# Will this change to a Trainium2 kernel pass its check?

The kernel runs 3 model parts in a row (falcon, hunyuan, whisper) on the 8 cores of one Trainium2 chip. It is written with Tile and Bass and kept as a source tree under src/, which a build step joins into one file. The check builds it, runs it in the instruction-level simulator with the race detector on, and compares the outputs with a reference. The source before the change passes.

## The change

~~~diff
--- a/src/common/order.py
+++ b/src/common/order.py
@@ -8,8 +8,15 @@
             waiting[0](waiting[1])
         waiting = second, result
     waiting[0](waiting[1])
-def pe_order(env):
-    return env.tc.manual_schedule(engines={PE_})
+def run_all(steps):
+    for _ in steps:
+        pass
+def weave(main, filler):
+    for _ in main:
+        next(filler, None)
+    run_all(filler)
+def pe_order(env, *more):
+    return env.tc.manual_schedule(engines={PE_, *more})
 @contextmanager
 def behind_loads(env, tile):
     gate = env.nc.sync.dma_start(out=_scratch(env)[0:1, :], in_=_few(tile))
--- a/src/falcon/mlp.py
+++ b/src/falcon/mlp.py
@@ -15,12 +15,12 @@
 def up(env):
     kept = env.kept
     h2T, w, cols = kept["f.h2T"], kept["f.w_up"], kept["f.cols"]
-    hid = env.tile("f.hid", [128, C.FT, 2, 128], BF)
+    hid = kept["f.hid"] = env.tile("f.hid", [128, C.FT, 2, 128], BF)
     for m in range(C.FT):
         ps = env.bank("f.up", [128, 2, 128], F32)
         accumulate(env, ps[:], [(w[m // 2][:, k, 128 * (m % 2) : 128 * (m % 2) + 128], h2T[:, :, k, :]) for k in range(C.KT)])
         env.nc.scalar.activation(out=hid[:, m, :, :], in_=ps[:], func=ACT.Gelu_apprx_tanh, bias=cols["b_up"][:, m : m + 1])
-    kept["f.hid"] = hid
+        yield
 def down(env, n, parts=((0, C.FT),)):
     nc, kept = env.nc, env.kept
     hid, w, x2 = kept["f.hid"], kept[f"f.w_down{n}"], kept["f.x2"]
--- a/src/falcon/out.py
+++ b/src/falcon/out.py
@@ -38,6 +38,7 @@
         center_scale(env, xn[:, side], x2[:, side], mv, 128)
         for k in range(4 * c, 4 * c + 4):
             to_columns(env, "f.tr2", h2T[:, 0, k, :], [xn[:, 128 * k : 128 * k + 128]], cols["g_m"][:, k : k + 1], cols["b_m"][:, k : k + 1], on_act=k % 2)
+        yield
     swap_with_pair(env, h2T[:, 1, :, :], h2T[:, 0, :, :])
     kept["f.h2T"] = h2T
 
--- a/src/falcon/plan.py
+++ b/src/falcon/plan.py
@@ -42,7 +42,7 @@
     Bank("f.row", 1),
     Bank("f.mt", 1),
     *(Bank(f"f.o{c}", c) for c in range(4)),
-    Bank("f.tr2", 4, bufs=2),
+    Bank("f.tr2", 0, bufs=4),
     Bank("f.up", 0, bufs=4),
     Bank("f.dn0", 0, banks=4),
     Bank("f.dn1", 4, banks=2),
--- a/src/hunyuan/attn.py
+++ b/src/hunyuan/attn.py
@@ -3,43 +3,55 @@
 from src.common.transpose import leave
 from src.common.types import BF, F32
 from src.hunyuan import config as C
+from src.hunyuan.qkv import SENT
 CUTS = ((0, 512), (512, C.T))
 Q = C.T // 2
 QT = Q // 128
+UNITS = [(h, half) for h in range(C.MINE) for half in range(2)]
 def run(env):
-    mixT = env.tile("h.mixT", [C.HD, 8, C.MINE, C.N], BF)
-    for h in range(C.MINE):
-        mix = env.tile("h.mix", [128, C.QT, C.HD], BF)
-        for half in range(2):
-            _unit(env, h, half, mix[:, QT * half : QT * half + QT, :])
-        pt = env.bank("h.mt", [C.HD, C.T], BF)
-        for i in range(C.QT):
-            env.nc.tensor.transpose(out=pt[:, 128 * i : 128 * i + 128], in_=mix[:, i, :], identity=env.consts.ident[:])
-        leave(env, mixT[:, :, h, :], pt[:].rearrange("p (s t) -> p s t", s=8), on_act=True)
-    mixG = env.tile("h.mixG", [C.HD, 8, C.MINE, C.N], BF)
-    flat = lambda t: t[:].rearrange("p s h t -> p s (h t)")
-    all_to_all(env, flat(mixG), flat(mixT), "R p S f -> S p R f")
-    env.kept["h.mixG"] = mixG
-def _unit(env, h, half, mix):
-    nc = env.nc
-    q, k, v = env.kept["h.q"][h], env.kept["h.k"][h], env.kept["h.v"]
-    first = Q * half
-    mz = env.kept["h.mz"].next()
+    mixT = env.kept["h.mixT"]
+    state = [dict() for _ in UNITS]
+    order = "s0 s1 w0 s2 v0 w1 s3 v1 m0 w2 v2 w3 v3 m1"
+    steps = {"s": _scores, "w": _weights, "v": _values}
+    for step in order.split():
+        n = int(step[1])
+        if step[0] == "m":
+            _turn(env, n, mixT)
+        else:
+            steps[step[0]](env, *UNITS[n], state[n])
+    flat = lambda t: t.rearrange("p s h t -> p s (h t)")
+    all_to_all(env, flat(env.kept["h.mixG"][0:SENT]), flat(mixT[:]), "R p S f -> S p R f")
+def _scores(env, h, half, unit):
+    q, k = env.kept["h.q"][h], env.kept["h.k"][h]
+    mz = unit["mz"] = env.kept["h.mz"].next()
     for i in range(QT):
-        at = first + 128 * i
+        at = Q * half + 128 * i
         ps = env.bank("h.sA", [128, C.T], F32)
         for a, b in CUTS:
-            nc.tensor.matmul(ps[:, a:b], lhsT=q[:, at : at + 128], rhs=k[:, a:b], start=True, stop=True)
+            env.nc.tensor.matmul(ps[:, a:b], lhsT=q[:, at : at + 128], rhs=k[:, a:b], start=True, stop=True)
         softmax.neg_max(env, mz[:, i, C.ROW_MAX : C.ROW_MAX + 1], ps[:])
-    softmax.rows_of(env, "h.row", mz, QT, 128, C.ROW_MAX, q[C.ROW_MAX : C.AUG, first : first + Q], on_act=True)
-    p = env.tile("h.p", [C.N, 8, Q], BF)
+def _weights(env, h, half, unit):
+    q, k = env.kept["h.q"][h], env.kept["h.k"][h]
+    side = slice(Q * half, Q * half + Q)
+    softmax.rows_of(env, "h.row", unit["mz"], QT, 128, C.ROW_MAX, q[C.ROW_MAX : C.AUG, side])
+    p = unit["p"] = env.tile("h.p", [C.N, 8, Q], BF)
     for j in range(8):
         ps = env.bank("h.sC", [C.N, Q], F32)
-        nc.tensor.matmul(ps[:], lhsT=k[:, C.N * j : C.N * j + C.N], rhs=q[:, first : first + Q], start=True, stop=True)
+        env.nc.tensor.matmul(ps[:], lhsT=k[:, C.N * j : C.N * j + C.N], rhs=q[:, side], start=True, stop=True)
         softmax.exp(env, p[:, j, :], ps[:])
+def _values(env, h, half, unit):
+    p, v = unit["p"], env.kept["h.v"]
+    if half == 0:
+        env.kept[f"h.mix{h}"] = env.tile("h.mix", [128, C.QT, C.HD], BF)
     po = env.bank("h.pv", [128, QT, C.HD + 1], F32)
     for i in range(QT):
         for j in range(8):
-            nc.tensor.matmul(po[:, i, :], lhsT=p[:, j, 128 * i : 128 * i + 128], rhs=v[:, j, h, :], start=j == 0, stop=j == 7)
-    softmax.divide(env, mix, po[:], env.tile("h.rec", [128, 4], F32))
+            env.nc.tensor.matmul(po[:, i, :], lhsT=p[:, j, 128 * i : 128 * i + 128], rhs=v[:, j, h, :], start=j == 0, stop=j == 7)
+    mix = env.kept[f"h.mix{h}"]
+    softmax.divide(env, mix[:, QT * half : QT * half + QT, :], po[:], env.tile("h.rec", [128, 4], F32))
+def _turn(env, h, mixT):
+    pt = env.bank("h.mt", [C.HD, C.T], BF)
+    for i in range(C.QT):
+        env.nc.tensor.transpose(out=pt[:, 128 * i : 128 * i + 128], in_=env.kept[f"h.mix{h}"][:, i, :], identity=env.consts.ident[:])
+    leave(env, mixT[0 : C.HD, :, h, :], pt[:].rearrange("p (s t) -> p s t", s=8), on_act=True)
 
--- a/src/hunyuan/mem.py
+++ b/src/hunyuan/mem.py
@@ -8,33 +8,39 @@
     for i, n in enumerate(("ck", "cv")):
         env.stream.fill(t[:, i, :, :], env.ins[f"hunyuan_w_{n}"].rearrange("(k p) c -> p k c", p=128))
     env.kept["h.w_ckv"] = t
+    mem = env.kept["h.mem"] = env.tile("h.mem", [128, 2, C.MD], BF)
+    env.stream.fill(mem[:], env.ins["hunyuan_mem"].rearrange("(t p) d -> p t d", p=128))
+def turn(env):
+    nc = env.nc
+    mem = env.kept.pop("h.mem")
+    memT = env.kept["h.memT"] = env.tile("h.memT", [128, C.MK, C.MEM], BF)
+    for k in range(0, C.MK, 4):
+        ps = env.bank("h.mtr", [128, 4, C.MEM], BF)
+        for i in range(4):
+            for t in range(2):
+                nc.tensor.transpose(out=ps[:, i, 128 * t : 128 * t + 128], in_=mem[:, t, 128 * (k + i) : 128 * (k + i) + 128], identity=env.consts.ident[:])
+        leave(env, memT[:, k : k + 4, :], ps[:], on_act=True)
 def run(env):
     nc, kept = env.nc, env.kept
-    w = kept["h.w_ckv"]
-    mems = []
-    for t in range(2):
-        mems.append(env.tile("h.mem", [128, C.MD], BF))
-        env.stream.fill(mems[t][:], env.ins["hunyuan_mem"][128 * t : 128 * t + 128, :])
-    memT = env.tile("h.memT", [128, C.MK, C.MEM], BF)
-    for k in range(C.MK):
-        to_columns(env, "h.mtr", memT[:, k, :], [m[:, 128 * k : 128 * k + 128] for m in mems], on_act=k % 2)
+    w, memT = kept["h.w_ckv"], kept["h.memT"]
     ck = env.tile("h.ck", [128, C.MINE, C.MEM], BF)
     nc.gpsimd.memset(ck[64:128], 0.0)
     nc.gpsimd.memset(ck[C.ROW_MAX : C.AUG], 1.0)
     cv = env.tile("h.cv", [128, 2, C.MINE, C.HD + 1], BF)
     nc.gpsimd.memset(cv[:, :, :, C.HD : C.HD + 1], 1.0)
+    normed = []
     for t in range(2):
-        side = slice(128 * t, 128 * t + 128)
         ps = env.bank("h.ckv", [128, 2, C.MINE, C.HD], F32)
-        out = ps[:].rearrange("p i h d -> p i (h d)")
+        out = ps[:].rearrange("p i h d -> p (i h d)")
         bias, row = env.rows.pair("h.ckv", 128, slice(0, 2 * C.COLS))
         nc.tensor.matmul(out, lhsT=bias, rhs=row, start=True, stop=False)
         for k in range(C.MK):
-            nc.tensor.matmul(out, lhsT=memT[:, k, side], rhs=w[:, :, k, :], start=False, stop=k == C.MK - 1)
+            nc.tensor.matmul(out, lhsT=memT[:, k, 128 * t : 128 * t + 128], rhs=w[:, :, k, :], start=False, stop=k == C.MK - 1)
         leave(env, cv[:, t, :, 0 : C.HD], ps[:, 1, :, :], on_act=True)
-        k_ = head_rms(env, "h.rms", ps[:, 0, :, :], C.EPS)
-        for h in range(C.MINE):
-            to_columns(env, "h.ctr", ck[0 : C.HD, h, side], [k_[:, h, :]], scale=kept["h.gain"][:, 1:2])
+        normed.append(head_rms(env, "h.rms", ps[:, 0, :, :], C.EPS))
+    yield
+    for h in range(C.MINE):
+        to_columns(env, "h.ctr", ck[0 : C.HD, h, :], [k_[:, h, :] for k_ in normed], scale=kept["h.gain"][:, 1:2])
     ckG = env.tile("h.ckG", [128, 8, C.MINE, C.MEM], BF)
     cvG = env.tile("h.cvG", [128, 8, 2, C.MINE * (C.HD + 1)], BF)
     all_gather(env, ckG[:].rearrange("p r h k -> p r (h k)"), ck[:].rearrange("p h k -> p (h k)"), "R p f -> S p R f")
--- a/src/hunyuan/mod.py
+++ b/src/hunyuan/mod.py
@@ -16,13 +16,13 @@
     nc.vector.tensor_tensor(out=silu[:], in0=th[:], in1=cond, op=ALU.mult)
     bias = env.tile("h.bmod", [1, C.MOD], BF)
     env.stream.fill(bias[:], env.ins["hunyuan_b_mod"].rearrange("(a d) -> a d", a=1))
-    ps = env.bank("h.mod", [1, 3, 512], F32)
     row = env.tile("h.modrow", [1, C.MOD], F32)
     for i, w in enumerate(kept["h.w_mod"]):
         cols = slice(PART * i, PART * i + PART)
-        pairs = [(silu[:, k : k + 1], w[:, k, :]) for k in range(C.KT)]
-        accumulate(env, ps[:, i, 0:PART], pairs)
-        nc.vector.tensor_tensor(out=row[:, cols], in0=ps[:, i, 0:PART], in1=bias[:, cols], op=ALU.add)
+        ps = env.bank("h.mod", [1, PART], F32)
+        accumulate(env, ps[:], [(silu[:, k : k + 1], w[:, k, :]) for k in range(C.KT)])
+        nc.vector.tensor_tensor(out=row[:, cols], in0=ps[:], in1=bias[:, cols], op=ALU.add)
+        yield
     whole = nc.dram_tensor("h_mod", [8, C.MOD], F32)
     all_gather(env, whole[:, :].rearrange("(p r) f -> p r f", p=1), row[:], "R p f -> S p R f")
     kept["h.modwhole"] = whole
@@ -32,6 +32,9 @@
     rows = kept["h.modrows"] = env.tile("h.modrows", [4 * C.KT, 128], F32)
     for i, j in enumerate((0, 1, 3, 4)):
         env.stream.fill(rows[C.KT * i : C.KT * i + C.KT, :], flat[C.D * j : C.D * j + C.D].rearrange("(k p) -> k p", p=128))
+def gates(env):
+    nc, kept = env.nc, env.kept
+    flat = kept["h.modwhole"][:, :].flatten()
     for key, j in (("h.m2", 2), ("h.m5", 5)):
         gate = kept[key] = env.tile(key, [C.N, C.D], F32)
         src = flat[C.D * j : C.D * j + C.D].rearrange("(a d) -> a d", a=1)
--- a/src/hunyuan/out.py
+++ b/src/hunyuan/out.py
@@ -10,9 +10,17 @@
 QUAD = 4 * C.HD
 SLOTS = [(k, min(2, C.KT - k)) for k in range(0, C.KT, 2)]
 def load_o(env):
-    w = env.ins["hunyuan_w_o"]
-    rows = lambda r: w[C.COLS * r : C.COLS * r + C.COLS, :].rearrange("(h p) c -> p h c", p=C.HD)
-    env.kept["h.w_o"] = [env.stream.load(rows(r), [C.HD, C.MINE, C.D]) for r in range(8)]
+    w, fill = env.ins["hunyuan_w_o"], env.stream.fill
+    env.kept["h.w_o"] = []
+    for r in range(8):
+        slot = env.stream.slot([128, C.MINE, C.D])
+        for h in range(C.MINE):
+            first = C.HD * (C.MINE * r + h)
+            rows = min(128, C.D - first)
+            fill(slot[0:rows, h, :], w[first : first + rows, :])
+            if rows < 128:
+                fill(slot[rows:128, h, :], w[0 : 128 - rows, :])
+        env.kept["h.w_o"].append(slot)
 def load_square(env, name):
     w = env.ins[f"hunyuan_w_{name}"]
     env.kept[f"h.w_{name}"] = [env.stream.load(w[128 * k : 128 * (k + n), :].rearrange("(j p) c -> p j c", p=128), [128, n, C.D]) for k, n in SLOTS]
--- a/src/hunyuan/plan.py
+++ b/src/hunyuan/plan.py
@@ -10,10 +10,10 @@
     Buf("h.modrow", 4224, "f.norm2", "f.up"),
     Buf("h.modrows", 512, "f.up", "f.down"),
     Buf("h.modcols", 192, "f.up", "h.norm2"),
-    Buf("h.m2", 4 * C.D, "f.up", "h.out"),
-    Buf("h.m5", 4 * C.D, "f.up", "h.end"),
-    Buf("h.mem", 2048, "f.norm2", "f.norm2", bufs=2),
-    Buf("h.memT", 4096, "f.norm2", "f.norm2"),
+    Buf("h.m2", 4 * C.D, "h.attn", "h.out"),
+    Buf("h.m5", 4 * C.D, "h.attn", "h.end"),
+    Buf("h.mem", 4096, "f.out", "f.out"),
+    Buf("h.memT", 4096, "f.out", "f.norm2"),
     Buf("h.ck", 1024, "f.norm2", "f.up"),
     Buf("h.cv", 712, "f.norm2", "f.up"),
     Buf("h.ckG", 8192, "f.out", "h.cross"),
@@ -35,7 +35,7 @@
     Buf("h.p", 8 * C.T, "h.attn", "h.attn", bufs=3),
     Buf("h.rec", 32, "h.attn", "h.cross", bufs=2),
     Buf("h.mix", C.QT * C.HD * 2, "h.attn", "h.attn", bufs=2),
-    Buf("h.mixT", 8 * C.MINE * C.N * 2, "h.attn", "h.out"),
+    Buf("h.mixT", 8 * C.MINE * C.N * 2, "h.norm", "h.out"),
     Buf("h.mixG", 8 * C.MINE * C.N * 2, "h.norm", "h.out"),
     Buf("h.x1", 4 * C.D, "h.out", "h.co"),
     Buf("h.x1b", 2 * C.D, "h.out", "h.cq"),
@@ -55,10 +55,10 @@
 ]
 BANKS = [
     Bank("h.vps", 0),
-    Bank("h.mod", 0, banks=3),
-    Bank("h.mtr", 0, bufs=2),
-    Bank("h.ckv", 1, bufs=1),
-    Bank("h.ctr", 0),
+    Bank("h.mod", 4, bufs=2),
+    Bank("h.mtr", 6, bufs=2),
+    Bank("h.ckv", 6, bufs=2),
+    Bank("h.ctr", 6, bufs=2),
     Bank("h.tr", 0, bufs=2),
     Bank("h.qk", 2, bufs=2),
     Bank("h.vv", 4, bufs=2),
--- a/src/hunyuan/qkv.py
+++ b/src/hunyuan/qkv.py
@@ -10,6 +10,7 @@
     for i, n in enumerate("qk"):
         env.stream.fill(qk[:, i, :, :], split(n))
     env.kept["h.w_qk"], env.kept["h.w_v"] = qk, env.stream.load(split("v"), [128, C.KT, C.COLS])
+SENT = 96
 def operands(env):
     nc = env.nc
     q = [env.tile(f"h.q{h}", [128, C.T], BF) for h in range(C.MINE)]
@@ -18,6 +19,10 @@
         nc.gpsimd.memset(q[h][64:128, :], 0.0)
         nc.gpsimd.memset(k[h][64:128, :], 0.0)
         nc.gpsimd.memset(k[h][C.ROW_MAX : C.AUG, :], 1.0)
+    mixG = env.kept["h.mixG"] = env.tile("h.mixG", [128, 8, C.MINE, C.N], BF)
+    nc.gpsimd.memset(mixG[SENT:128], 0.0)
+    mixT = env.kept["h.mixT"] = env.tile("h.mixT", [SENT, 8, C.MINE, C.N], BF)
+    nc.gpsimd.memset(mixT[64:SENT], 0.0)
     v = env.tile("h.v", [C.N, 8, C.MINE, C.HD + 1], BF)
     nc.gpsimd.memset(v[:, :, :, C.HD : C.HD + 1], 1.0)
     env.kept |= {"h.q": q, "h.k": k, "h.v": v, "h.mz": MaxColumns(env, "h.mz", [128, 3, C.AUG], 3)}
--- a/src/schedule.py
+++ b/src/schedule.py
@@ -1,8 +1,9 @@
 from src.common import biasrows, consts, stream
 from src.common.arena import Arena
 from src.common.biasrows import BiasRows
-from src.common.order import behind_loads, behind_sends, pe_order
+from src.common.order import behind_loads, behind_sends, pe_order, run_all, weave
 from src.common.stream import Stream
+from src.common.types import DVE_
 from src.falcon import attn as f_attn
 from src.falcon import finish as f_finish
 from src.falcon import mlp as f_mlp
@@ -62,8 +63,8 @@
     f_qkv.queries_keys(env, 1, 0, 512)
     f_qkv.queries_keys(env, 1, 512, 512)
     f_attn.pair(env, 1)
+    h_mem.load(env)
     h_mod.load(env)
-    h_mem.load(env)
     w_prepare.run(env)
     w_mem.load(env)
     w_mem.begin(env)
@@ -71,17 +72,24 @@
     h_prepare.run(env)
     with pe_order(env):
         f_out.first_half(env)
+        h_mem.turn(env)
         f_out.run(env)
-        h_mod.run(env)
-        f_out.norm(env)
-        h_mem.run(env)
+        mod = h_mod.run(env)
+        next(mod)
+        weave(f_out.norm(env), mod)
+        mem = h_mem.run(env)
+        next(mem)
         with behind_loads(env, env.kept["f.h2T"][:, 1, :, :]):
             f_mlp.load_up(env, range(4, 16))
             f_mlp.load_down(env, 0)
-        f_mlp.up(env)
+        up = f_mlp.up(env)
+        for _ in range(4):
+            next(up)
+        run_all(mem)
+        run_all(up)
         h_mod.fetch(env)
         f_mlp.load_down(env, 1)
-        _all(f_mlp.down(env, 0))
+        run_all(f_mlp.down(env, 0))
         f_mlp.load_down(env, 2)
         for i in (0, 1):
             w_mem.fetch(env, i)
@@ -91,56 +99,55 @@
         f_mlp.finish(env, 0)
         h_norm.add(env, 0)
         h_norm.add(env, 1)
-        _all(f_mlp.down(env, 1))
+        run_all(f_mlp.down(env, 1))
         h_qkv.load(env)
-        last_pass = f_mlp.down(env, 2, ((0, 10), (10, 32)))
+        last_pass = f_mlp.down(env, 2, ((0, 12), (12, 32)))
         next(last_pass)
         f_mlp.finish(env, 1)
         h_norm.add(env, 2)
         h_norm.run(env)
-        _all(last_pass)
+        run_all(last_pass)
         f_mlp.finish(env, 2)
         for i in (0, 1):
+            w_mem.fetch(env, i + 2)
             w_mem.piece(env, i)
         with behind_sends(env, env.kept["h.hG"]):
             f_finish.run(env)
         with behind_loads(env, env.kept["h.hG"]):
-            for i in (2, 3):
-                w_mem.fetch(env, i)
             h_out.load_o(env)
         h_qkv.run(env)
-    with behind_loads(env, env.kept["h.q"][0]):
-        f_finish.store(env)
-    h_out.load_square(env, "cq")
-    h_cross.operands(env)
-    h_attn.run(env)
-    with pe_order(env):
-        for i in (2, 3):
-            w_mem.piece(env, i)
-            w_mem.fetch(env, i + 2)
+        with behind_loads(env, env.kept["h.q"][0]):
+            f_finish.store(env)
+            h_out.load_square(env, "cq")
+        h_mod.gates(env)
+        h_cross.operands(env)
+        h_attn.run(env)
+        w_mem.fetch(env, 4)
+        w_mem.piece(env, 2)
         h_out.load_square(env, "co")
         h_out.run(env)
         h_mlp.load_up(env, range(0, 4))
-        w_mem.piece(env, 4)
+        w_mem.fetch(env, 5)
+        w_mem.piece(env, 3)
         h_out.cross_q(env)
         h_cross.run(env)
+        w_mem.piece(env, 4)
         h_out.cross_out(env)
         w_mem.piece(env, 5)
         h_out.norm2(env)
         with behind_loads(env, env.kept["h.h2T"][:, 1, :, :]):
             h_mlp.load_up(env, range(4, 12))
+            w_attn.load_self(env)
             h_mlp.load_down(env)
+            w_out.load(env)
+            w_attn.load_cross(env)
+            w_mlp.load(env)
+        w_attn.operands(env)
         h_mlp.up(env)
-    w_attn.operands(env)
-    w_attn.load_self(env)
-    w_out.load(env)
-    w_attn.load_cross(env)
-    w_mlp.load(env)
-    for i in h_mlp.down(env):
-        w_layer.take(env, i)
-        h_finish.send(env, i)
+    with pe_order(env, DVE_):
+        for i in h_mlp.down(env):
+            w_layer.take(env, i)
+            h_finish.send(env, i)
+        w_layer.begin(env)
     w_layer.run(env)
-def _all(steps):
-    for _ in steps:
-        pass
 
--- a/src/whisper/attn.py
+++ b/src/whisper/attn.py
@@ -5,9 +5,9 @@
 from src.whisper import config as C
 from src.whisper.mem import load_heads
 def load_self(env):
-    env.kept["w.w_qk"], env.kept["w.w_v"] = load_heads(env, "q", "k"), load_heads(env, "v")
+    env.kept["w.w_qk"], env.kept["w.w_v"] = load_heads(env, "w.wqk", "q", "k"), load_heads(env, "w.wv", "v")
 def load_cross(env):
-    env.kept["w.w_cq"] = load_heads(env, "cq")
+    env.kept["w.w_cq"] = load_heads(env, "w.wcq", "cq")
 def _heads_T(env, name, x, count):
     ps = env.bank("w.qT", [C.HD, count, C.N], BF)
     for h in range(count):
--- a/src/whisper/layer.py
+++ b/src/whisper/layer.py
@@ -11,15 +11,15 @@
     x = env.kept.setdefault("w.x", [])
     x.append(env.tile(f"w.part_x{i}", [C.N, b - a], BF))
     from_rank0(env, x[i][:], env.kept["h.y1"][i][:, 0 : b - a])
-def _joined(env):
-    x = env.tile("w.x", [C.N, C.D], BF)
+def begin(env):
+    x = env.kept["w.xall"] = env.tile("w.x", [C.N, C.D], BF)
     stats = RowStats(env, "w.ln", C.N, len(CUTS))
     for i, (a, b) in enumerate(CUTS):
         env.nc.vector.tensor_copy(out=x[:, a:b], in_=env.kept["w.x"][i][:])
         stats.add(i, x[:, a:b])
-    return x, stats.finish(C.EPS)
+    env.kept["w.mv"] = stats.finish(C.EPS)
 def run(env):
-    x, mv = _joined(env)
+    x, mv = env.kept["w.xall"], env.kept["w.mv"]
     mixG = attn.self_attention(env, out.norm(env, x[:], "a", mv))
     x1 = env.tile("w.x1", [C.N, C.D], F32)
     out.project(env, mixG, 0, x[:], x1[:])
--- a/src/whisper/mem.py
+++ b/src/whisper/mem.py
@@ -1,20 +1,19 @@
 import concourse.bass as bass
+from src.common.order import run_all, weave
 from src.common.transpose import leave
 from src.common.types import BF, F32
 from src.whisper import config as C
 from src.whisper.prepare import first_column
-def load_heads(env, *names):
-    t = env.stream.slot([128, len(names), C.KT, C.COLS])
+def load_heads(env, buf, *names):
+    t = env.tile(buf, [128, len(names), C.KT, C.COLS], BF)
     at = first_column(env.nc.sync)
     for i, n in enumerate(names):
         env.stream.fill(t[:, i, :, :], env.ins[f"whisper_w_{n}"].rearrange("(k p) c -> p k c", p=128)[:, :, bass.ds(at, C.COLS)])
     return t
 ITEM = 256
+PIECES = C.MEM // ITEM
 def load(env):
-    w = env.kept["w.w_ckv"] = env.tile("w.wckv", [128, 2, C.KT, C.COLS], BF)
-    at = first_column(env.nc.sync)
-    for i, n in enumerate(("ck", "cv")):
-        env.stream.fill(w[:, i, :, :], env.ins[f"whisper_w_{n}"].rearrange("(k p) c -> p k c", p=128)[:, :, bass.ds(at, C.COLS)])
+    env.kept["w.w_ckv"] = load_heads(env, "w.wckv", "ck", "cv")
 def begin(env):
     nc = env.nc
     ck = env.kept["w.ck"] = env.tile("w.ck", [128, C.MINE, C.MEM], BF)
@@ -26,21 +25,31 @@
     mem = env.kept[f"w.mem{i}"] = env.tile("w.mem", [128, 2, C.D], BF)
     env.stream.fill(mem[:], env.ins["whisper_mem"][ITEM * i : ITEM * i + ITEM, :].rearrange("(t p) d -> p t d", p=128))
 def piece(env, i):
-    nc, kept = env.nc, env.kept
-    mem, w, cols, cv = kept.pop(f"w.mem{i}"), kept["w.w_ckv"], kept["w.cols"], kept["w.cv"]
-    memT = env.tile("w.memT", [128, C.KT, ITEM], BF)
+    if i == 0:
+        run_all(_turn(env, 0))
+    weave(_multiply(env, i), _turn(env, i + 1) if i + 1 < PIECES else iter(()))
+def _turn(env, i):
+    nc = env.nc
+    mem = env.kept.pop(f"w.mem{i}")
+    memT = env.kept[f"w.memT{i}"] = env.tile("w.memT", [128, C.KT, ITEM], BF)
     for k in range(0, C.KT, 2):
         ps = env.bank("w.mtr", [128, 2, ITEM], BF)
         for j in range(2):
             for t in range(2):
                 nc.tensor.transpose(out=ps[:, j, 128 * t : 128 * t + 128], in_=mem[:, t, 128 * (k + j) : 128 * (k + j) + 128], identity=env.consts.ident[:])
         leave(env, memT[:, k : k + 2, :], ps[:], on_act=True)
+        yield
+def _multiply(env, i):
+    nc, kept = env.nc, env.kept
+    memT, w, cols, cv = kept.pop(f"w.memT{i}"), kept["w.w_ckv"], kept["w.cols"], kept["w.cv"]
     frames = slice(ITEM * i, ITEM * i + ITEM)
     for heads, width, bias in (((0, 1), 128, "b_ck"), ((2,), 64, "b_ck2")):
         ps = env.bank("w.mm", [width, ITEM], F32)
         first = C.HD * heads[0]
         for k in range(C.KT):
             nc.tensor.matmul(ps[:], lhsT=w[:, 0, k, first : first + width], rhs=memT[:, k, :], start=k == 0, stop=k == C.KT - 1)
+            if k % 5 == 4:
+                yield
         for j, h in enumerate(heads):
             side = slice(64 * j, 64 * j + 64)
             leave(env, kept["w.ck"][0 : C.HD, h, frames], ps[side, :], bias=cols[bias][side, 0:1], on_act=True)
@@ -52,4 +61,5 @@
         for k in range(C.KT):
             nc.tensor.matmul(out, lhsT=memT[:, k, 128 * t : 128 * t + 128], rhs=w[:, 1, k, :], start=False, stop=k == C.KT - 1)
         leave(env, cv[:, 2 * i + t, :, 0 : C.HD], pv[:], on_act=True)
+        yield
 
--- a/src/whisper/mlp.py
+++ b/src/whisper/mlp.py
@@ -3,9 +3,10 @@
 from src.whisper import config as C
 from src.whisper.out import blocks
 def load(env):
-    up, down = env.ins["whisper_w_up"], env.ins["whisper_w_down"]
-    env.kept["w.w_up"] = [env.stream.load(up[640 * i : 640 * i + 640, :].rearrange("(k p) c -> p k c", p=128), [128, 5, C.FF_CORE]) for i in range(2)]
-    env.kept["w.w_down"] = [env.stream.load(down[128 * a : 128 * b, :].rearrange("(k p) c -> p k c", p=128), [128, b - a, C.D]) for a, b in ((0, 3), (3, 5))]
+    up = env.kept["w.w_up"] = env.tile("w.wup", [128, C.KT, C.FF_CORE], BF)
+    env.stream.fill(up[:], env.ins["whisper_w_up"].rearrange("(k p) c -> p k c", p=128))
+    down = env.kept["w.w_down"] = env.tile("w.wdown", [128, C.FT, C.D], BF)
+    env.stream.fill(down[:], env.ins["whisper_w_down"].rearrange("(k p) c -> p k c", p=128))
 def run(env, hT, x2):
     nc, kept = env.nc, env.kept
     ps = env.bank("w.up", [C.N, C.FF_CORE], F32)
@@ -13,7 +14,7 @@
         bias, row = env.rows.pair("w.up", C.N, c)
         nc.tensor.matmul(ps[:, c], lhsT=bias, rhs=row, start=True, stop=False)
         for k in range(C.KT):
-            nc.tensor.matmul(ps[:, c], lhsT=hT[:, k, :], rhs=kept["w.w_up"][k // 5][:, k % 5, c], start=False, stop=k == C.KT - 1)
+            nc.tensor.matmul(ps[:, c], lhsT=hT[:, k, :], rhs=kept["w.w_up"][:, k, c], start=False, stop=k == C.KT - 1)
     hid = env.tile("w.hid", [C.N, C.FF_CORE], BF)
     nc.scalar.activation(out=hid[:], in_=ps[:], func=ACT.Gelu_apprx_tanh)
     hidT = env.tile("w.hidT", [128, C.FT, C.N], BF)
@@ -23,7 +24,7 @@
         bias, row = env.rows.pair("w.down", C.N, c, scale=kept["w.eighth"])
         nc.tensor.matmul(ps[:, c], lhsT=bias, rhs=row, start=True, stop=False)
         for m in range(C.FT):
-            nc.tensor.matmul(ps[:, c], lhsT=hidT[:, m, :], rhs=kept["w.w_down"][m // 3][:, m % 3, c], start=False, stop=m == C.FT - 1)
+            nc.tensor.matmul(ps[:, c], lhsT=hidT[:, m, :], rhs=kept["w.w_down"][:, m, c], start=False, stop=m == C.FT - 1)
     part = env.tile("w.part", [C.N, 8, C.PART], BF)
     nc.vector.scalar_tensor_tensor(out=part[:].rearrange("p s c -> p (s c)"), in0=x2[:], scalar=0.125, in1=ps[:], op0=ALU.mult, op1=ALU.add)
     parts = env.tile("w.parts", [C.N, 8, C.PART], BF)
--- a/src/whisper/out.py
+++ b/src/whisper/out.py
@@ -5,7 +5,7 @@
 from src.common.types import ALU, BF, F32
 from src.whisper import config as C
 def load(env):
-    w = env.kept["w.w_out"] = env.stream.slot([128, 2, C.KT, C.PART])
+    w = env.kept["w.w_out"] = env.tile("w.wout", [128, 2, C.KT, C.PART], BF)
     for i, n in enumerate(("o", "co")):
         env.stream.fill(w[:, i, :, :], env.ins[f"whisper_w_{n}"].rearrange("(k p) c -> p k c", p=128))
 def norm(env, x, name, mv=None):
--- a/src/whisper/plan.py
+++ b/src/whisper/plan.py
@@ -6,12 +6,18 @@
     Buf("w.vcols", 512, "f.out", "w.mlp"),
     Buf("w.wckv", 4 * C.KT * C.COLS, "f.out", "h.co"),
     Buf("w.mem", 4 * C.D, "f.out", "h.co", bufs=2),
-    Buf("w.memT", C.KT * 512, "f.out", "h.co"),
+    Buf("w.memT", C.KT * 512, "f.out", "h.co", bufs=2),
     Buf("w.ck", C.MINE * C.MEM * 2, "f.out", "w.cross"),
     Buf("w.cv", C.MT * C.MINE * (C.HD + 1) * 2, "f.out", "w.cross"),
     Buf("w.eighth", 32, "f.out", "w.mlp"),
     Buf("w.y", 2 * C.PART, "w.out", "w.out2"),
     *(Buf(f"w.yG{i}", 2 * C.D, "h.out", "w.out2") for i in range(2)),
+    Buf("w.wqk", 4 * C.KT * C.COLS, "h.norm2", "w.self"),
+    Buf("w.wv", 2 * C.KT * C.COLS, "h.norm2", "w.self"),
+    Buf("w.wout", 4 * C.KT * C.PART, "h.norm2", "w.out2"),
+    Buf("w.wcq", 2 * C.KT * C.COLS, "h.norm2", "w.cross"),
+    Buf("w.wup", 2 * C.KT * C.FF_CORE, "h.norm2", "w.mlp"),
+    Buf("w.wdown", 2 * C.FT * C.D, "h.norm2", "w.mlp"),
     *(Buf(f"w.part_x{i}", 1024, "h.out", "w.self") for i in range(3)),
     Buf("w.x", 2 * C.D, "w.self", "w.out"),
     Buf("w.ln.stats", 96, "w.self", "w.mlp"),
@@ -19,10 +25,10 @@
     Buf("w.xn", 2 * C.D, "w.self", "w.mlp"),
     Buf("w.hT", C.KT * C.N * 2, "w.self", "w.mlp", bufs=2),
     Buf("w.qk", 4 * C.COLS, "w.self", "w.cross"),
-    *(Buf(f"w.qT{i}", C.MINE * C.N * 2, "w.self", "w.cross") for i in range(2)),
-    Buf("w.kT", C.MINE * C.N * 2, "w.self", "w.self"),
-    Buf("w.v", C.MINE * (C.HD + 1) * 2, "w.self", "w.self"),
-    *(Buf(f"w.mz{i}", C.MINE * C.AUG * 2, "w.self", "w.cross") for i in range(2)),
+    *(Buf(f"w.qT{i}", C.MINE * C.N * 2, "h.up", "w.cross") for i in range(2)),
+    Buf("w.kT", C.MINE * C.N * 2, "h.up", "w.self"),
+    Buf("w.v", C.MINE * (C.HD + 1) * 2, "h.up", "w.self"),
+    *(Buf(f"w.mz{i}", C.MINE * C.AUG * 2, "h.up", "w.cross") for i in range(2)),
     Buf("w.p", C.MINE * C.N * 2, "w.self", "w.self"),
     Buf("w.cp", C.MT * C.N * 2, "w.cross", "w.cross", bufs=3),
     Buf("w.rec", 32, "w.self", "w.cross", bufs=2),
~~~

## Review

The diff moves many Buf live ranges in src/hunyuan/plan.py and src/whisper/plan.py and adds six weight tiles. In which order do the calls of src/schedule.py stand before the change, up to line 109?

~~~text
$ cat -n src/schedule.py | sed -n '30,109p'
30	from src.whisper import plan as w_plan
31	from src.whisper import prepare as w_prepare
32	STAGES = [*f_plan.STAGES, *h_plan.STAGES, *w_plan.STAGES]
33	def buffers():
34	    first, last = STAGES[0], STAGES[-1]
35	    shared = [*consts.bufs(first, last), *biasrows.bufs(first, last), *stream.bufs(first, last)]
36	    return [*shared, *f_plan.BUFS, *h_plan.BUFS, *w_plan.BUFS]
37	def arena(tc, stack):
38	    return Arena(tc, stack, buffers(), [*f_plan.BANKS, *h_plan.BANKS, *w_plan.BANKS], STAGES)
39	def run(env):
40	    consts.build(env)
41	    env.stream = Stream(env)
42	    env.rows = BiasRows(env)
43	    f_norm.load(env, [0, 1])
44	    f_prepare.run(env)
45	    f_qkv.load(env, "q")
46	    f_norm.load(env, [2, 3])
47	    f_qkv.load(env, "k")
48	    f_qkv.load(env, "v")
49	    f_norm.run(env, [0, 1])
50	    f_norm.run(env, [2, 3])
51	    f_norm.load(env, [4, 5, 6, 7])
52	    f_prepare.score_operands(env)
53	    f_qkv.queries_keys(env, 0, 0, 256)
54	    f_qkv.queries_keys(env, 0, 256, 256)
55	    f_qkv.values(env, range(0, 4))
56	    f_norm.run(env, [4, 5, 6, 7])
57	    f_prepare.rows(env)
58	    f_out.load(env)
59	    f_qkv.queries_keys(env, 0, 512, 512)
60	    f_qkv.values(env, range(4, 8))
61	    f_attn.pair(env, 0)
62	    f_qkv.queries_keys(env, 1, 0, 512)
63	    f_qkv.queries_keys(env, 1, 512, 512)
64	    f_attn.pair(env, 1)
65	    h_mod.load(env)
66	    h_mem.load(env)
67	    w_prepare.run(env)
68	    w_mem.load(env)
69	    w_mem.begin(env)
70	    f_mlp.load_up(env, range(0, 4))
71	    h_prepare.run(env)
72	    with pe_order(env):
73	        f_out.first_half(env)
74	        f_out.run(env)
75	        h_mod.run(env)
76	        f_out.norm(env)
77	        h_mem.run(env)
78	        with behind_loads(env, env.kept["f.h2T"][:, 1, :, :]):
79	            f_mlp.load_up(env, range(4, 16))
80	            f_mlp.load_down(env, 0)
81	        f_mlp.up(env)
82	        h_mod.fetch(env)
83	        f_mlp.load_down(env, 1)
84	        _all(f_mlp.down(env, 0))
85	        f_mlp.load_down(env, 2)
86	        for i in (0, 1):
87	            w_mem.fetch(env, i)
88	        h_mod.columns(env)
89	        h_qkv.operands(env)
90	        h_norm.begin(env)
91	        f_mlp.finish(env, 0)
92	        h_norm.add(env, 0)
93	        h_norm.add(env, 1)
94	        _all(f_mlp.down(env, 1))
95	        h_qkv.load(env)
96	        last_pass = f_mlp.down(env, 2, ((0, 10), (10, 32)))
97	        next(last_pass)
98	        f_mlp.finish(env, 1)
99	        h_norm.add(env, 2)
100	        h_norm.run(env)
101	        _all(last_pass)
102	        f_mlp.finish(env, 2)
103	        for i in (0, 1):
104	            w_mem.piece(env, i)
105	        with behind_sends(env, env.kept["h.hG"]):
106	            f_finish.run(env)
107	        with behind_loads(env, env.kept["h.hG"]):
108	            for i in (2, 3):
109	                w_mem.fetch(env, i)
~~~

The lines show the phase order of src/schedule.py from line 40 to 109, and line 38 gives all Buf and Bank lists to Arena. How does Arena in src/common/arena.py place a Buf by its first and last stage?

~~~text
$ cat -n src/common/arena.py | sed -n '1,80p'
1	import math
2	import random
3	from dataclasses import dataclass
4	import concourse.bass as bass
5	ALIGN = 32
6	BANK = 2048
7	SBUF_BYTES = 212_000
8	@dataclass(frozen=True)
9	class Buf:
10	    name: str
11	    size: int
12	    first: str
13	    last: str
14	    bufs: int = 1
15	@dataclass(frozen=True)
16	class Bank:
17	    name: str
18	    at: int
19	    banks: int = 1
20	    bufs: int = 1
21	def pack(bufs, stages, limit=SBUF_BYTES, tries=200):
22	    order = {s: i for i, s in enumerate(stages)}
23	    spans = {b.name: (order[b.first], order[b.last]) for b in bufs}
24	    sizes = {b.name: -(-b.size // ALIGN) * ALIGN * b.bufs for b in bufs}
25	    best = None
26	    for n in range(tries):
27	        dice = random.Random(n)
28	        weight = {b.name: sizes[b.name] * (1 + (n > 0) * dice.random()) for b in bufs}
29	        whole = {b.name: spans[b.name][1] - spans[b.name][0] >= len(stages) - 1 for b in bufs}
30	        where = _place(sorted(sizes, key=lambda b: (not whole[b], -weight[b], b)), sizes, spans)
31	        peak = max(where[b] + sizes[b] for b in where)
32	        if best is None or peak < best[0]:
33	            best = peak, where
34	        if peak <= limit:
35	            break
36	    assert best[0] <= limit, f"arena: needs {best[0]} bytes of {limit}"
37	    return best[1]
38	def _place(names, sizes, spans):
39	    placed, where = [], {}
40	    for name in names:
41	        (lo, hi), size, at = spans[name], sizes[name], 0
42	        for start, end, first, last in sorted(placed):
43	            if first <= hi and lo <= last and start < at + size and at < end:
44	                at = end
45	        placed.append((at, at + size, lo, hi))
46	        where[name] = at
47	    return where
48	class Arena:
49	    def __init__(self, tc, stack, bufs, banks, stages):
50	        self.bufs = {b.name: b for b in bufs}
51	        self.banks = {b.name: b for b in banks}
52	        assert len(self.bufs) == len(bufs) and len(self.banks) == len(banks), "arena: a name is used twice"
53	        self.where = pack(bufs, stages)
54	        self.sbuf = stack.enter_context(tc.tile_pool(name="arena", bufs=1))
55	        self.psum = stack.enter_context(tc.tile_pool(name="banks", bufs=1, space=bass.MemoryType.PSUM))
56	    def tile(self, name, shape, dtype):
57	        b = self.bufs[name]
58	        size = -(-b.size // ALIGN) * ALIGN
59	        return _view(self.sbuf, name, shape, dtype, size, b.bufs, self.where[name])
60	    def bank(self, name, shape, dtype):
61	        b = self.banks[name]
62	        return _view(self.psum, name, shape, dtype, b.banks * BANK, b.bufs, b.at * BANK)
63	def _view(pool, name, shape, dtype, size, bufs, offset):
64	    count = math.prod(shape[1:])
65	    assert count * dtype_size(dtype) <= size, f"arena: {name} {shape} does not fit {size} bytes"
66	    label = name.replace(".", "_")
67	    flat = pool.tile([128, size // dtype_size(dtype)], dtype, name=label, tag=label, bufs=bufs, offset=offset)
68	    names = "abcd"[: len(shape) - 1]
69	    spread = f"p ({' '.join(names)}) -> p {' '.join(names)}"
70	    return flat[0 : shape[0], 0:count].rearrange(spread, **dict(zip(names, shape[1:])))
71	def dtype_size(dtype):
72	    return 2 if "bfloat16" in str(dtype) else 4
~~~

Arena.pack lets two Buf names share bytes when their stage spans do not meet, and line 36 asserts a peak of at most 212000 bytes. Banks are fixed by the at field and may overlap. Which spans, sizes and banks does src/hunyuan/plan.py hold, and do its old h.mod, h.mtr, h.ckv and h.ctr banks stand where the diff says?

~~~text
$ cat -n src/hunyuan/plan.py | sed -n '1,80p'
1	from src.common.arena import Bank, Buf
2	from src.hunyuan import config as C
3	STAGES = ["h.norm", "h.qkv", "h.attn", "h.out", "h.cq", "h.cross", "h.co", "h.norm2", "h.up", "h.down", "h.end"]
4	BUFS = [
5	    Buf("h.vrows", 256, "f.norm2", "f.norm2"),
6	    Buf("h.vcols", 256, "f.norm2", "h.up"),
7	    Buf("h.gain", 32, "f.norm2", "h.qkv"),
8	    Buf("h.silu", 64, "f.norm2", "f.norm2", bufs=3),
9	    Buf("h.bmod", 2112, "f.norm2", "f.norm2"),
10	    Buf("h.modrow", 4224, "f.norm2", "f.up"),
11	    Buf("h.modrows", 512, "f.up", "f.down"),
12	    Buf("h.modcols", 192, "f.up", "h.norm2"),
13	    Buf("h.m2", 4 * C.D, "f.up", "h.out"),
14	    Buf("h.m5", 4 * C.D, "f.up", "h.end"),
15	    Buf("h.mem", 2048, "f.norm2", "f.norm2", bufs=2),
16	    Buf("h.memT", 4096, "f.norm2", "f.norm2"),
17	    Buf("h.ck", 1024, "f.norm2", "f.up"),
18	    Buf("h.cv", 712, "f.norm2", "f.up"),
19	    Buf("h.ckG", 8192, "f.out", "h.cross"),
20	    Buf("h.cvG", 8 * 712, "f.out", "h.cross"),
21	    Buf("h.rms.sq", 1408, "f.norm2", "h.qkv", bufs=2),
22	    Buf("h.rms.ss", 64, "f.norm2", "h.qkv", bufs=3),
23	    Buf("h.rms.out", 704, "f.norm2", "h.qkv", bufs=2),
24	    Buf("h.rms2.sq", C.D, "h.cq", "h.cq", bufs=2),
25	    Buf("h.rms2.ss", 32, "h.cq", "h.cq", bufs=2),
26	    Buf("h.rms2.out", C.D // 2, "h.cq", "h.cq", bufs=2),
27	    Buf("h.ln.stats", 96, "f.down", "h.norm2", bufs=2),
28	    Buf("h.ln.mv", 32, "f.down", "h.norm2", bufs=2),
29	    Buf("h.xn", 2 * C.D, "h.norm", "h.norm2"),
30	    Buf("h.hT", C.KT * C.N * 2, "h.norm", "h.norm"),
31	    Buf("h.hG", 8 * C.KT * C.N * 2, "f.norm2", "h.qkv"),
32	    *(Buf(f"h.{n}{h}", C.T * 2, "h.norm", "h.attn") for n in "qk" for h in range(C.MINE)),
33	    Buf("h.v", 8 * C.MINE * (C.HD + 1) * 2, "h.norm", "h.attn"),
34	    *(Buf(f"h.mz{i}", 3 * C.AUG * 2, "h.norm", "h.attn") for i in range(3)),
35	    Buf("h.p", 8 * C.T, "h.attn", "h.attn", bufs=3),
36	    Buf("h.rec", 32, "h.attn", "h.cross", bufs=2),
37	    Buf("h.mix", C.QT * C.HD * 2, "h.attn", "h.attn", bufs=2),
38	    Buf("h.mixT", 8 * C.MINE * C.N * 2, "h.attn", "h.out"),
39	    Buf("h.mixG", 8 * C.MINE * C.N * 2, "h.norm", "h.out"),
40	    Buf("h.x1", 4 * C.D, "h.out", "h.co"),
41	    Buf("h.x1b", 2 * C.D, "h.out", "h.cq"),
42	    Buf("h.x1T", C.KT * C.N * 2, "h.out", "h.cq"),
43	    Buf("h.cq", C.HEADS * C.N * 2, "h.attn", "h.cross"),
44	    Buf("h.cmz0", C.HEADS * C.AUG * 2, "h.attn", "h.cross"),
45	    Buf("h.cp", 8 * C.N * 2, "h.cross", "h.cross", bufs=4),
46	    Buf("h.cmix", 2 * C.D, "h.cross", "h.co"),
47	    Buf("h.cmixT", C.KT * C.N * 2, "h.co", "h.co"),
48	    Buf("h.x2", 4 * C.D, "h.co", "h.end"),
49	    Buf("h.h2T", 2 * C.KT * C.N * 2, "h.out", "h.up"),
50	    Buf("h.hid", C.FT * 2 * C.N * 2, "h.up", "h.down"),
51	    Buf("h.part", 1024, "h.down", "h.end", bufs=2),
52	    *(Buf(f"h.got{i}", 1024, "h.norm2", "h.end") for i in range(3)),
53	    Buf("h.ff", 2048, "h.down", "h.end", bufs=2),
54	    *(Buf(f"h.y1{i}", 1024, "h.down", "w.cross") for i in range(3)),
55	]
56	BANKS = [
57	    Bank("h.vps", 0),
58	    Bank("h.mod", 0, banks=3),
59	    Bank("h.mtr", 0, bufs=2),
60	    Bank("h.ckv", 1, bufs=1),
61	    Bank("h.ctr", 0),
62	    Bank("h.tr", 0, bufs=2),
63	    Bank("h.qk", 2, bufs=2),
64	    Bank("h.vv", 4, bufs=2),
65	    Bank("h.qkT", 0, bufs=2),
66	    Bank("h.sA", 4, banks=2, bufs=2),
67	    Bank("h.sC", 2, bufs=2),
68	    Bank("h.pv", 0),
69	    Bank("h.row", 1),
70	    Bank("h.mt", 1),
71	    Bank("h.o", 2, bufs=2),
72	    Bank("h.cqps", 2, bufs=2),
73	    Bank("h.cqT", 4, bufs=2),
74	    Bank("h.cA", 2, banks=2, bufs=2),
75	    Bank("h.crow", 0, banks=2),
76	    Bank("h.cC", 2, banks=2, bufs=2),
77	    Bank("h.cpv", 0, bufs=2),
78	    Bank("h.cops", 2, bufs=2),
79	    Bank("h.up", 0, bufs=4),
80	    Bank("h.dn", 0, banks=2, bufs=2),
~~~

Arena.pack decides sharing from spans alone, and the diff adds w.wqk, w.wv, w.wout, w.wcq, w.wup and w.wdown from h.norm2 on. Which spans, sizes, banks and stages does src/whisper/plan.py hold around its two hunks?

~~~text
$ cat -n src/whisper/plan.py | sed -n '1,80p'
1	from src.common.arena import Bank, Buf
2	from src.whisper import config as C
3	STAGES = ["w.self", "w.out", "w.cross", "w.out2", "w.mlp", "w.end"]
4	BUFS = [
5	    Buf("w.vrows", 256, "f.out", "f.out"),
6	    Buf("w.vcols", 512, "f.out", "w.mlp"),
7	    Buf("w.wckv", 4 * C.KT * C.COLS, "f.out", "h.co"),
8	    Buf("w.mem", 4 * C.D, "f.out", "h.co", bufs=2),
9	    Buf("w.memT", C.KT * 512, "f.out", "h.co"),
10	    Buf("w.ck", C.MINE * C.MEM * 2, "f.out", "w.cross"),
11	    Buf("w.cv", C.MT * C.MINE * (C.HD + 1) * 2, "f.out", "w.cross"),
12	    Buf("w.eighth", 32, "f.out", "w.mlp"),
13	    Buf("w.y", 2 * C.PART, "w.out", "w.out2"),
14	    *(Buf(f"w.yG{i}", 2 * C.D, "h.out", "w.out2") for i in range(2)),
15	    *(Buf(f"w.part_x{i}", 1024, "h.out", "w.self") for i in range(3)),
16	    Buf("w.x", 2 * C.D, "w.self", "w.out"),
17	    Buf("w.ln.stats", 96, "w.self", "w.mlp"),
18	    Buf("w.ln.mv", 32, "w.self", "w.mlp", bufs=2),
19	    Buf("w.xn", 2 * C.D, "w.self", "w.mlp"),
20	    Buf("w.hT", C.KT * C.N * 2, "w.self", "w.mlp", bufs=2),
21	    Buf("w.qk", 4 * C.COLS, "w.self", "w.cross"),
22	    *(Buf(f"w.qT{i}", C.MINE * C.N * 2, "w.self", "w.cross") for i in range(2)),
23	    Buf("w.kT", C.MINE * C.N * 2, "w.self", "w.self"),
24	    Buf("w.v", C.MINE * (C.HD + 1) * 2, "w.self", "w.self"),
25	    *(Buf(f"w.mz{i}", C.MINE * C.AUG * 2, "w.self", "w.cross") for i in range(2)),
26	    Buf("w.p", C.MINE * C.N * 2, "w.self", "w.self"),
27	    Buf("w.cp", C.MT * C.N * 2, "w.cross", "w.cross", bufs=3),
28	    Buf("w.rec", 32, "w.self", "w.cross", bufs=2),
29	    Buf("w.mix", 2 * C.COLS, "w.self", "w.out2", bufs=2),
30	    *(Buf(f"w.mixG{i}", 16 * C.COLS, "h.out", "w.out2") for i in range(2)),
31	    Buf("w.mixall", 2 * C.D, "w.out", "w.out2"),
32	    Buf("w.mixT", C.KT * C.N * 2, "w.out", "w.out2"),
33	    Buf("w.x1", 4 * C.D, "w.out", "w.out2"),
34	    Buf("w.x2", 4 * C.D, "w.out2", "w.mlp"),
35	    Buf("w.hid", 2 * C.FF_CORE, "w.mlp", "w.mlp"),
36	    Buf("w.hidT", C.FT * C.N * 2, "w.mlp", "w.mlp"),
37	    Buf("w.part", 2 * C.D, "w.mlp", "w.end"),
38	    Buf("w.parts", 2 * C.D, "h.out", "w.end"),
39	    Buf("w.sum", 4 * C.PART, "w.end", "w.end"),
40	    Buf("w.y2", 2 * C.PART, "w.end", "w.end"),
41	    Buf("w.y2G", 2 * C.D, "h.out", "w.end"),
42	]
43	BANKS = [
44	    Bank("w.vps", 7),
45	    Bank("w.mtr", 6),
46	    Bank("w.mm", 7),
47	    Bank("w.tr", 0, bufs=2),
48	    Bank("w.tr4", 0, bufs=4),
49	    Bank("w.qk", 2),
50	    Bank("w.vv", 3),
51	    Bank("w.qT", 1),
52	    Bank("w.s", 5),
53	    Bank("w.row", 1),
54	    Bank("w.sT", 7),
55	    Bank("w.pv", 4),
56	    Bank("w.o", 5),
57	    Bank("w.cA", 2, banks=3, bufs=2),
58	    Bank("w.cpv", 0),
59	    Bank("w.cC", 2, banks=3, bufs=2),
60	    Bank("w.up", 2, banks=2),
61	    Bank("w.dn", 5, banks=3),
62	]
~~~

With the diff h.mixT begins at h.norm, where h.mixG already began, and h_qkv.operands stands at line 89, ahead of the f_mlp.down passes 1 and 2. Operands of w.qT, w.kT, w.v and w.mz begin at h.up. Which Falcon buffers and banks live in f.down or later, and what are its stages?

~~~text
$ cat -n src/falcon/plan.py | sed -n '1,70p'
1	from src.common.arena import Bank, Buf
2	from src.falcon import config as C
3	STAGES = ["f.norm", "f.qkv", "f.attn", "f.out", "f.norm2", "f.up", "f.down", "f.end"]
4	BUFS = [
5	    Buf("f.vrows", 256, "f.norm", "f.norm"),
6	    Buf("f.vcols", 512, "f.norm", "f.down"),
7	    Buf("f.x", 4096, "f.norm", "f.norm", bufs=4),
8	    Buf("f.xn", 4096, "f.norm", "f.norm", bufs=5),
9	    *(Buf(f"f.w{n}", C.KT * C.COLS * 2, "f.norm", "f.attn") for n in "qkv"),
10	    Buf("f.ln.stats", 96, "f.norm", "f.norm2", bufs=2),
11	    Buf("f.ln.mv", 32, "f.norm", "f.norm2", bufs=3),
12	    Buf("f.hT", C.KT * C.T * 2, "f.norm", "f.attn"),
13	    *(Buf(f"f.{n}{h}", C.T * 2, "f.norm", "f.attn") for n in "qk" for h in range(C.HEADS)),
14	    Buf("f.alibi", 2048, "f.norm", "f.norm"),
15	    Buf("f.alibi_part", 3 * 2048, "f.norm", "f.norm"),
16	    Buf("f.slope", 32, "f.norm", "f.norm", bufs=2),
17	    Buf("f.iota", 2048, "f.norm", "f.norm"),
18	    Buf("f.v", C.TT * C.HEADS * (C.HD + 1) * 2, "f.norm", "f.attn"),
19	    *(Buf(f"f.mz{i}", 4 * (C.ROW_MAX + 1) * 2, "f.norm", "f.attn") for i in range(3)),
20	    Buf("f.early", 32, "f.attn", "f.attn", bufs=2),
21	    Buf("f.p", 8 * 1024, "f.attn", "f.attn", bufs=3),
22	    Buf("f.rec", 32, "f.attn", "f.attn", bufs=2),
23	    Buf("f.mix", C.TT * 128 * 2, "f.attn", "f.attn", bufs=2),
24	    Buf("f.mixT", 2048, "f.attn", "f.out", bufs=2),
25	    *(Buf(f"f.mixG{n}", 2048, "f.norm", "f.out") for n in range(2)),
26	    Buf("f.xo", 4096, "f.attn", "f.out"),
27	    Buf("f.x2", 8192, "f.out", "h.norm"),
28	    Buf("f.xn2", 4096, "f.norm2", "f.norm2"),
29	    Buf("f.h2T", 2 * 4096, "f.out", "f.up"),
30	    Buf("f.hid", C.FT * 256 * 2, "f.up", "h.norm"),
31	    Buf("f.part", 2048, "f.down", "h.norm", bufs=2),
32	    *(Buf(f"f.got{n}", 2048 if n == 0 else 1024, "f.norm2", "h.norm") for n in range(3)),
33	    Buf("f.y0", 4096, "f.down", "h.out"),
34	]
35	BANKS = [
36	    Bank("f.vps", 7),
37	    Bank("f.tr", 0, bufs=2),
38	    Bank("f.mm", 2, bufs=2),
39	    Bank("f.sA", 4, bufs=2),
40	    Bank("f.sC", 6, bufs=2),
41	    Bank("f.pv", 0),
42	    Bank("f.row", 1),
43	    Bank("f.mt", 1),
44	    *(Bank(f"f.o{c}", c) for c in range(4)),
45	    Bank("f.tr2", 4, bufs=2),
46	    Bank("f.up", 0, bufs=4),
47	    Bank("f.dn0", 0, banks=4),
48	    Bank("f.dn1", 4, banks=2),
49	    Bank("f.dn2", 2, banks=2),
50	]
~~~

The plan spans alone do not say which tiles whisper takes early. The diff moves w_attn.operands ahead of h_mlp.up. Which tiles does operands in src/whisper/attn.py allocate and fill, and which engine writes them and what reads them?

~~~text
$ cat -n src/whisper/attn.py | sed -n '1,75p'
1	from src.common import softmax
2	from src.common.exchange import all_gather
3	from src.common.transpose import leave
4	from src.common.types import ALU, BF, F32
5	from src.whisper import config as C
6	from src.whisper.mem import load_heads
7	def load_self(env):
8	    env.kept["w.w_qk"], env.kept["w.w_v"] = load_heads(env, "q", "k"), load_heads(env, "v")
9	def load_cross(env):
10	    env.kept["w.w_cq"] = load_heads(env, "cq")
11	def _heads_T(env, name, x, count):
12	    ps = env.bank("w.qT", [C.HD, count, C.N], BF)
13	    for h in range(count):
14	        env.nc.tensor.transpose(out=ps[:, h, :], in_=x[:, C.HD * h : C.HD * h + C.HD], identity=env.consts.ident[: C.N, : C.N])
15	    return ps
16	def _gathered(env, mix, which):
17	    mixG = env.tile(f"w.mixG{which}", [C.N, 8, C.COLS], BF)
18	    all_gather(env, mixG[:], mix[:].rearrange("p h d -> p (h d)"), "R p f -> S p R f")
19	    return mixG
20	def operands(env):
21	    nc, kept = env.nc, env.kept
22	    kept["w.mz"] = softmax.MaxColumns(env, "w.mz", [C.N, C.MINE, C.AUG], 2)
23	    kept["w.q"] = [env.tile(f"w.qT{i}", [128, C.MINE, C.N], BF) for i in range(2)]
24	    k_ = kept["w.k"] = env.tile("w.kT", [128, C.MINE, C.N], BF)
25	    for t in (*kept["w.q"], k_):
26	        nc.gpsimd.memset(t[C.ROW_MAX : 128], 0.0)
27	    nc.gpsimd.memset(k_[C.ROW_MAX : C.AUG], 1.0)
28	    v = kept["w.v"] = env.tile("w.v", [C.N, C.MINE, C.HD + 1], BF)
29	    nc.gpsimd.memset(v[:, :, C.HD : C.HD + 1], 1.0)
30	def self_attention(env, hT):
31	    nc, kept, c = env.nc, env.kept, env.consts
32	    v = kept["w.v"]
33	    ps = env.bank("w.qk", [C.N, 2, C.COLS], F32)
34	    pv = env.bank("w.vv", [C.N, C.MINE, C.HD], F32)
35	    vflat = pv[:].rearrange("p h d -> p (h d)")
36	    for out, side in ((ps[:].rearrange("p i c -> p (i c)"), slice(0, 2 * C.COLS)), (vflat, slice(2 * C.COLS, 3 * C.COLS))):
37	        bias, row = env.rows.pair("w.qkv", C.N, side)
38	        nc.tensor.matmul(out, lhsT=bias, rhs=row, start=True, stop=False)
39	    for k in range(C.KT):
40	        last = k == C.KT - 1
41	        nc.tensor.matmul(ps[:], lhsT=hT[:, k, :], rhs=kept["w.w_qk"][:, :, k, :], start=False, stop=last)
42	        nc.tensor.matmul(vflat, lhsT=hT[:, k, :], rhs=kept["w.w_v"][:, 0, k, :], start=False, stop=last)
43	    qk = env.tile("w.qk", [C.N, 2, C.COLS], BF)
44	    nc.vector.tensor_scalar(out=qk[:, 0, :], in0=ps[:, 0, :], scalar1=C.SCALE, scalar2=None, op0=ALU.mult)
45	    nc.scalar.copy(out=qk[:, 1, :], in_=ps[:, 1, :])
46	    nc.scalar.copy(out=v[:, :, 0 : C.HD], in_=pv[:])
47	    q, k_, mz = kept["w.q"][0], kept["w.k"], kept["w.mz"].next()
48	    pt = _heads_T(env, "w.qT", qk[:].rearrange("p i c -> p (i c)"), 2 * C.MINE)
49	    leave(env, q[0 : C.HD], pt[:, 0 : C.MINE, :])
50	    leave(env, k_[0 : C.HD], pt[:, C.MINE :, :], on_act=True)
51	    s = env.bank("w.s", [C.N, C.MINE, C.N], F32)
52	    for h in range(C.MINE):
53	        nc.tensor.matmul(s[:, h, :], lhsT=q[:, h, :], rhs=k_[:, h, :], start=True, stop=False)
54	        nc.tensor.matmul(s[:, h, :], lhsT=c.ident[: C.N, : C.N], rhs=c.mask_qk[: C.N, : C.N], start=False, stop=True)
55	    softmax.neg_max(env, mz[:, :, C.ROW_MAX], s[:])
56	    softmax.rows_of(env, "w.row", mz, C.MINE, C.N, C.ROW_MAX, q[C.ROW_MAX : C.AUG, :, :].rearrange("p h t -> p (h t)"))
57	    sT = env.bank("w.sT", [C.N, C.MINE, C.N], F32)
58	    for h in range(C.MINE):
59	        nc.tensor.matmul(sT[:, h, :], lhsT=k_[:, h, :], rhs=q[:, h, :], start=True, stop=False)
60	        nc.tensor.matmul(sT[:, h, :], lhsT=c.ident[: C.N, : C.N], rhs=c.mask_kq[: C.N, : C.N], start=False, stop=True)
61	    p = env.tile("w.p", [C.N, C.MINE, C.N], BF)
62	    softmax.exp(env, p[:], sT[:])
63	    po = env.bank("w.pv", [C.N, C.MINE, C.HD + 1], F32)
64	    for h in range(C.MINE):
65	        nc.tensor.matmul(po[:, h, :], lhsT=p[:, h, :], rhs=v[:, h, :], start=True, stop=True)
66	    mix = env.tile("w.mix", [C.N, C.MINE, C.HD], BF)
67	    softmax.divide(env, mix[:], po[:], env.tile("w.rec", [128, 4], F32))
68	    return _gathered(env, mix, 0)
69	def cross_attention(env, hT):
70	    nc, kept = env.nc, env.kept
71	    ck, cv = kept["w.ck"], kept["w.cv"]
72	    ps = env.bank("w.qk", [C.N, C.COLS], F32)
73	    bias, row = env.rows.pair("w.cqv", C.N, slice(0, C.COLS))
74	    nc.tensor.matmul(ps[:], lhsT=bias, rhs=row, start=True, stop=False)
75	    for k in range(C.KT):
~~~

Of the Falcon buffers that reach h.norm, f.x2, f.hid, f.part and f.got end there and f.y0 ends at h.out; w_attn.operands takes w.mz, w.qT, w.kT and w.v, which all start at h.up. A new hazard: the diff puts fetch of piece 2 before piece 0, while w.mem has bufs=2 and piece 0 still reads buffer 0. What does Tile do when a slot is requested whose old tile has later readers?

~~~text
$ grep -rnE '[Rr]eleas|[Dd]eadlock' docs
(library or docs, not printed)
~~~

The search pointed to programming-models/02-tile.md, lines 36 to 92 on reuse, 206 on manual order, and 246 on releases that depend on all accessors of a tile. What do the lines around 30 to 66 say of a pool slot when the old tile has uses written after the request of the new tile?

~~~text
$ cat -n docs/trainium-docs/programming-models/02-tile.md | sed -n '24,68p'
(library or docs, not printed)
~~~

The page says a tile with an offset waits at its first write for the last use of earlier tiles on its bytes, so fetch 2 ahead of the transposes of piece 0 waits rather than overwrites. The next hazard is DVE in written order around h_mlp.down. What does down in src/hunyuan/mlp.py write on vector, yield, and wait for?

~~~text
$ cat -n src/hunyuan/mlp.py | sed -n '1,70p'
1	from src.common.exchange import swap_with_pair
2	from src.common.matmul import accumulate
3	from src.common.types import ACT, ALU, BF, F32
4	from src.hunyuan import config as C
5	def load_up(env, slots):
6	    w = env.ins["hunyuan_w_up"]
7	    env.kept.setdefault("h.w_up", []).extend(env.stream.load(w[:, 256 * m : 256 * m + 256].rearrange("(k p) c -> p k c", p=128), [128, C.KT, 256]) for m in slots)
8	def load_down(env):
9	    w = env.ins["hunyuan_w_down"]
10	    env.kept["h.w_down"] = [
11	        [env.stream.load(w[1024 * m : 1024 * m + 1024, c].rearrange("(k p) c -> p k c", p=128), [128, 8, c.stop - c.start]) for m in range(C.FT // 8)]
12	        for c in C.CHUNKS
13	    ]
14	def up(env):
15	    kept = env.kept
16	    h2T, w, cols = kept["h.h2T"], kept["h.w_up"], kept["h.cols"]
17	    hid = env.tile("h.hid", [128, C.FT, 2, C.N], BF)
18	    for m in range(C.FT):
19	        ps = env.bank("h.up", [128, 2, C.N], F32)
20	        accumulate(env, ps[:], [(w[m // 2][:, k, 128 * (m % 2) : 128 * (m % 2) + 128], h2T[:, :, k, :]) for k in range(C.KT)])
21	        env.nc.scalar.activation(out=hid[:, m, :, :], in_=ps[:], func=ACT.Gelu_apprx_tanh, bias=cols["b_up"][:, m : m + 1])
22	    kept["h.hid"] = hid
23	def down(env):
24	    nc, kept = env.nc, env.kept
25	    hid, gate, x2 = kept["h.hid"], kept["h.m5"], kept["h.x2"]
26	    kept["h.y1"] = []
27	    for i, c in enumerate(C.CHUNKS):
28	        width, w = c.stop - c.start, kept["h.w_down"][i]
29	        ps = env.bank("h.dn", [C.N, 2, 512], F32)
30	        bias, row = env.rows.pair("h.down", C.N, c)
31	        nc.tensor.matmul(ps[:, 1, 0:width], lhsT=bias, rhs=row, start=True, stop=False)
32	        for m in range(C.FT):
33	            for who in range(2):
34	                nc.tensor.matmul(ps[:, who, 0:width], lhsT=hid[:, m, 1 - who, :], rhs=w[m // 8][:, m % 8, :], start=m == 0 and who == 0, stop=m == C.FT - 1)
35	        part = env.tile("h.part", [C.N, width], BF)
36	        nc.vector.tensor_tensor(out=part[:], in0=ps[:, 0, 0:width], in1=gate[:, c], op=ALU.mult)
37	        got = env.tile(f"h.got{i}", [C.N, width], BF)
38	        swap_with_pair(env, got[:], part[:])
39	        ff = env.tile("h.ff", [C.N, width], F32)
40	        nc.vector.tensor_tensor(out=ff[:], in0=ps[:, 1, 0:width], in1=gate[:, c], op=ALU.mult)
41	        nc.vector.tensor_tensor(out=x2[:, c], in0=ff[:], in1=x2[:, c], op=ALU.add)
42	        y1 = env.tile(f"h.y1{i}", [C.N, width], BF)
43	        nc.vector.tensor_tensor(out=y1[:], in0=x2[:, c], in1=got[:], op=ALU.add)
44	        kept["h.y1"].append(y1)
45	        yield i
~~~

The manual order also depends on the exchanges: the diff lets other cores write only partitions 0 to 95 of h.mixG. How do all_to_all, the swaps and from_rank0 in src/common/exchange.py allow remote writes, and which tiles and semaphores do they list?

~~~text
$ cat -n src/common/exchange.py | sed -n '1,80p'
1	import itertools
2	import concourse.bass as bass
3	from concourse.replica_groups import get_cc_xor_peer_info
4	from concourse.libnrt import get_dma_mask_from_physical, logical_to_physical_core_id
5	from src.common.types import CORES, SP_
6	_COUNT = itertools.count()
7	def all_gather(env, dst, src, repeat, sizes=None):
8	    _broadcast(env, dst, src, repeat=repeat, sizes=sizes)
9	def all_to_all(env, dst, src, rearrange, sizes=None):
10	    _broadcast(env, dst, src, rearrange=rearrange, sizes=sizes)
11	def _broadcast(env, dst, src, **how):
12	    nc, tc = env.nc, env.tc
13	    arrived, sent = _semaphores(tc)
14	    done = {}
15	    with tc.tile_critical(done=done):
16	        send = nc.gpsimd.remote_dma_broadcast_einops(dst, src, remote_sem=arrived, local_sem=sent, **how)
17	        done |= {(arrived, send.ins.remote_sem_inc()): [_whole(dst)], (sent, nc.gpsimd.remote_dma_broadcast_local_sem_inc): [_whole(src)]}
18	def swap_with_pair(env, dst, src):
19	    nc, tc = env.nc, env.tc
20	    arrived, sent = _semaphores(tc)
21	    with tc.tile_critical(done={(arrived, 16): [_whole(dst)], (sent, 16): [_whole(src)]}):
22	        for arm in nc.gpsimd.switch_core_id(n=128):
23	            to = get_cc_xor_peer_info(arm.logical, 1)
24	            nc.gpsimd.remote_dma(dst, src, remote_sem=arrived, local_sem=sent, pid=to.peer_pid, routing_id=to.peer_routing_id, dma_engine_mask=to.peer_dma_mask)
25	def _whole(ap):
26	    return ap.tensor.ap()
27	def _semaphores(tc):
28	    count = next(_COUNT)
29	    return tc.alloc_semaphore(f"arrived{count}"), tc.alloc_semaphore(f"sent{count}")
30	def to_rank0(env, whole, pieces):
31	    nc, tc = env.nc, env.tc
32	    arrived, sent = _semaphores(tc)
33	    count = len(pieces(0))
34	    src = _whole(pieces(0)[0][1])
35	    done = {(sent, 16 * count): [src]}
36	    with tc.tile_critical(done=done):
37	        for arm in nc.gpsimd.switch_core_id(n=128):
38	            rank = arm.logical % CORES
39	            pid, rid, mask = _route(arm, 0)
40	            for dst, piece in pieces(rank):
41	                nc.gpsimd.remote_dma(dst, piece, remote_sem=arrived, local_sem=sent, pid=pid, routing_id=rid, dma_engine_mask=mask)
42	            _add(nc, sent, (16 - _bits(mask)) * count)
43	            total = sum(_bits(_route_mask(arm, r)) for r in range(CORES)) * count
44	            if rank:
45	                _add(nc, arrived, total)
46	        done[(arrived, total)] = [_whole(whole)]
47	def from_rank0(env, dst, src):
48	    nc, tc = env.nc, env.tc
49	    arrived, sent = _semaphores(tc)
50	    with tc.tile_critical(done={(arrived, 2): [_whole(dst)], (sent, 16): [_whole(src)]}):
51	        for arm in nc.gpsimd.switch_core_id(n=128):
52	            if arm.logical % CORES:
53	                _add(nc, sent, 16)
54	                continue
55	            free, sends = 0xFFFF, []
56	            routes = sorted((_route(arm, r) for r in range(CORES)), key=lambda route: _bits(route[2]))
57	            for pid, rid, mask in routes:
58	                engines = [b for b in range(16) if mask & free & (1 << b)][:2]
59	                mine = sum(1 << b for b in engines)
60	                free &= ~mine
61	                sends.append(bass.RemoteDMATransfer(dma_engine_mask=mine, src=bass.Src(src), dst=bass.Dst(dst, rid=rid, pnc=pid, write_sem=arrived)))
62	            nc.gpsimd.remote_dma_fused(sends, local_sem=sent)
63	def _add(nc, sem, n):
64	    if n:
65	        nc.gpsimd.sem_inc(sem, n)
66	def store_on_rank0(env, pairs):
67	    for arm in env.tc.SwitchCoreId([SP_], n=128):
68	        if arm.logical % CORES == 0:
69	            for out, whole in pairs:
70	                env.nc.sync.dma_start(out=out, in_=whole)
71	def _physical(arm, rank):
72	    return logical_to_physical_core_id(arm.logical - arm.logical % CORES + rank)
73	def _route(arm, rank):
74	    there = _physical(arm, rank)
75	    return there % CORES, arm.pa.rid, get_dma_mask_from_physical(arm.pa.phys, there)
76	def _route_mask(arm, sender):
77	    return get_dma_mask_from_physical(_physical(arm, sender), arm.pa.phys)
78	def _bits(mask):
79	    return bin(mask).count("1")
~~~

A further hazard is the stream ring and its queue, since fetch 2 waits for the transposes of piece 0 to free its slot, and Whisper weights leave eight ring slots for six own tiles. How many slots and bytes does src/common/stream.py hold, and on which queue does fill issue?

~~~text
$ cat -n src/common/stream.py | sed -n '1,60p'
1	from src.common.arena import Buf
2	from src.common.types import BF, P
3	SLOT = 8192
4	SLOTS = 8
5	def bufs(first, last):
6	    return [Buf("w.ring", SLOT, first, last, bufs=SLOTS)]
7	class Stream:
8	    def __init__(self, env):
9	        self.env = env
10	    def load(self, src, shape):
11	        t = self.slot(shape)
12	        self.fill(t, src)
13	        return t
14	    def slot(self, shape):
15	        return self.env.tile("w.ring", shape, BF)
16	    def fill(self, part, src):
17	        self.env.nc.sync.dma_start(out=part, in_=src)
18	def rows(w, first, count, cols=None):
19	    part = w[first : first + P * count, :] if cols is None else w[first : first + P * count, cols]
20	    return part.rearrange("(j p) c -> p j c", p=P)
~~~

Each exchange uses own semaphores, so counts are separate, and no ready handshake is shown in those lines. The ring has 8 slots filled by nc.sync. load_o fills 8 slots, load_square cq waits for them, and the new h_mod.gates is written after it. Do behind_loads and behind_sends in src/common/order.py force later sync loads into written order?

~~~text
$ cat -n src/common/order.py | sed -n '1,50p'
1	from contextlib import contextmanager
2	from src.common.types import BF, PE_
3	def one_behind(steps):
4	    waiting = None
5	    for first, second in steps:
6	        result = first()
7	        if waiting:
8	            waiting[0](waiting[1])
9	        waiting = second, result
10	    waiting[0](waiting[1])
11	def pe_order(env):
12	    return env.tc.manual_schedule(engines={PE_})
13	@contextmanager
14	def behind_loads(env, tile):
15	    gate = env.nc.sync.dma_start(out=_scratch(env)[0:1, :], in_=_few(tile))
16	    with env.tc.issue_after(gate.ins):
17	        yield
18	@contextmanager
19	def behind_sends(env, tile):
20	    few = _few(tile)
21	    t = env.tile("c.gate", [1, few.shape[-1]], few.dtype)
22	    gate = env.nc.gpsimd.tensor_copy(out=t[:], in_=few)
23	    with env.tc.issue_after(gate.ins):
24	        yield
25	def _few(tile):
26	    names = "bcdef"[: len(tile.shape) - 1]
27	    flat = tile.rearrange(f"a {' '.join(names)} -> a ({' '.join(names)})") if len(names) > 1 else tile
28	    return flat[0:1, 0:16]
29	def _scratch(env):
30	    if "c.scratch" not in env.kept:
31	        env.kept["c.scratch"] = env.nc.dram_tensor("gate_scratch", [1, 16], BF)
32	    return env.kept["c.scratch"]
~~~

Order.py shows that issue_after is given the gate and wraps the block; lines after the block are outside it, so h_mod.gates is likely free to load m2 ahead of cq loads that wait for ring slots. The packed peak was not computed, and the bodies of finish and out files stayed unseen. What does the check of the changed kernel report?

## Verdict

1. The change weaves PE work, moves loads and operands, gives Whisper weights six own tiles outside the ring, widens h.mixG to 128 partitions and puts DVE in written order around h_mlp.down.
2. fetch 2 now precedes piece 0, though w.mem has two buffers. The Tile page makes a first write wait for the last use of earlier tiles on its bytes; stream.py:17 loads on nc.sync and turn 0 runs on PE. fetch 3, 4 and 5 follow the turns of 1, 2 and 3.
3. No exchange.py function waits for a ready signal. h.mixG still starts at h.norm, ahead of the h.hG gather. Remote writes take partitions 0-95, the memset 96-127. w.memT ends at h.co, and piece 5 precedes norm2.
4. Semaphores are fresh per exchange (exchange.py:27-29), so reordered exchanges share no count.
5. w_attn.operands (attn.py:20-29) takes w.mz, w.qT, w.kT and w.v, all now starting at h.up.
6. DVE order: h.y1 waits for the pair's part, sent before it (mlp.py:35-43); begin follows the loop.
7. order.py:16 gates only the block, so h_mod.gates is likely not held behind cq.
8. Banks: f.tr2 0-3 beside h.mod 4-5 and h.mtr, h.ckv, h.ctr 6-7; overlapping tiles wait.
9. Open: arena peak (arena.py:36), bodies of h_out and finish. The h.m2 and h.m5 spans shrink, so fit is likely. Weighed heaviest was hazard 2; it comes out as a wait.

Forecast: passes.

## The check

~~~text
tile_stack_falcon_hunyuan_whisper.py: 45 modules, 1930 lines
Relative error of output 0 in the simulator: 4.730e-03
Relative error of output 1 in the simulator: 5.083e-03
Relative error of output 2 in the simulator: 6.748e-03
1 passed
~~~

## What the pass rests on

The check passed with relative errors of 4.730e-03, 5.083e-03 and 6.748e-03, so the arena peak fits and fetch 2 ahead of piece 0 builds. What does the check report when w.memT loses its second buffer, while weave still puts the transposes of piece i + 1 between the matmuls of piece i?

The second buffer of w.memT lets the transposes of piece i + 1 leave the single w.mtr bank while piece i is still multiplied. With one buffer, the first leave of piece i + 1 has to wait for the last matmul of piece i on w.memT. The next transposes wait for that leave to free w.mtr, yet weave writes them ahead of that last matmul, and pe_order fixes the order of PE. This is a cycle, so Tile's scheduler should stop the build with a deadlock.

~~~diff
--- a/src/whisper/plan.py
+++ b/src/whisper/plan.py
@@ -6,7 +6,7 @@
     Buf("w.vcols", 512, "f.out", "w.mlp"),
     Buf("w.wckv", 4 * C.KT * C.COLS, "f.out", "h.co"),
     Buf("w.mem", 4 * C.D, "f.out", "h.co", bufs=2),
-    Buf("w.memT", C.KT * 512, "f.out", "h.co", bufs=2),
+    Buf("w.memT", C.KT * 512, "f.out", "h.co"),
     Buf("w.ck", C.MINE * C.MEM * 2, "f.out", "w.cross"),
     Buf("w.cv", C.MT * C.MINE * (C.HD + 1) * 2, "f.out", "w.cross"),
     Buf("w.eighth", 32, "f.out", "w.mlp"),
~~~

Likely a deadlock at the build, before the 8 cores run.

~~~text
tile_stack_falcon_hunyuan_whisper.py: 45 modules, 1930 lines
E   concourse.bass_interp.DeadlockException: Deadlock detected!
E   Tile w_qT0_6542 (needed by I-6545, InstMemset from src/whisper/attn.py:26) is waiting for a slot of tag 'w_qT0' (without tag= or offset=, a tile's tag is its name) of pool 'arena' (bufs=1); live tiles on the bytes of that tag's free slots: h_cvG_2258.
E   Tile w_kT_6544 (needed by I-6547, InstMemset from src/whisper/attn.py:26) is waiting for a slot of tag 'w_kT' (without tag= or offset=, a tile's tag is its name) of pool 'arena' (bufs=1); live tiles on the bytes of that tag's free slots: h_cvG_2258.
E   Tile h_got2_8961 (needed by I-10577, InstRemoteWaitInc from src/common/exchange.py:21) is waiting for a slot of tag 'h_got2' (without tag= or offset=, a tile's tag is its name) of pool 'arena' (bufs=1); live tiles on the bytes of that tag's free slots: h_cvG_2258.
E   Tile h_got1_7940 (needed by I-10559, InstRemoteWaitInc from src/common/exchange.py:21) is waiting for a slot of tag 'h_got1' (without tag= or offset=, a tile's tag is its name) of pool 'arena' (bufs=1); live tiles on the bytes of that tag's free slots: h_cvG_2258, w_wckv_1573.
E   Tile w_y2G_10456 (needed by I-10625, InstRemoteWaitInc from src/common/exchange.py:15) is waiting for a slot of tag 'w_y2G' (without tag= or offset=, a tile's tag is its name) of pool 'arena' (bufs=1); live tiles on the bytes of that tag's free slots: h_k1_3204, h_q0_3201, h_q1_3202.
E   Tile w_yG1_10344 (needed by I-10613, InstRemoteWaitInc from src/common/exchange.py:15) is waiting for a slot of tag 'w_yG1' (without tag= or offset=, a tile's tag is its name) of pool 'arena' (bufs=1); live tiles on the bytes of that tag's free slots: h_mz2_3219.
E   Tile w_parts_10446 (needed by I-10619, InstRemoteWaitInc from src/common/exchange.py:15) is waiting for a slot of tag 'w_parts' (without tag= or offset=, a tile's tag is its name) of pool 'arena' (bufs=1); live tiles on the bytes of that tag's free slots: h_k0_3203, h_k1_3204.
E   Tile w_memT_3987 (needed by I-3993, InstTensorCopy from src/common/transpose.py:17) is waiting for a slot of tag 'w_memT' (without tag= or offset=, a tile's tag is its name) of pool 'arena' (bufs=1); all of that tag's slots are held by w_memT_3950.
E   Tile w_mtr_3999 (needed by I-4000, InstMatmult from src/whisper/mem.py:39) is waiting for a slot of tag 'w_mtr' (without tag= or offset=, a tile's tag is its name) of pool 'banks' (bufs=1); all of that tag's slots are held by w_mtr_3988.
E   Tile w_mem_4063 (needed by I-4064, InstDMACopy from src/common/stream.py:17) is waiting for a slot of tag 'w_mem' (without tag= or offset=, a tile's tag is its name) of pool 'arena' (bufs=2); all of that tag's slots are held by w_mem_3193, w_mem_3948.
E   Tile w_ring_4734 (needed by I-4735, InstDMACopy from src/common/stream.py:17) is waiting for a slot of tag 'w_ring' (without tag= or offset=, a tile's tag is its name) of pool 'arena' (bufs=8); all of that tag's slots are held by w_ring_3561, w_ring_3564, w_ring_4716, w_ring_4719, w_ring_4722, w_ring_4725, w_ring_4728, w_ring_4731.
E   If the tiles on a line above must be live at the same time, raise bufs= for their tag or give some of them another tag.
E   If tiles on the same bytes must be live at the same time, give one of them other bytes, for example with offset= or a larger ring window.
Core 0 deadlocked waiting for tile slot w_qT0_6542 (space=SB, bytes=73728, tag=Some("w_qT0_arena_95")) in I-6545
Core 0 deadlocked waiting for tile slot w_kT_6544 (space=SB, bytes=73728, tag=Some("w_kT_arena_95")) in I-6547
Core 0 deadlocked waiting for tile slot h_got2_8961 (space=SB, bytes=131072, tag=Some("h_got2_arena_95")) in I-10577
Core 0 deadlocked waiting for tile slot h_got1_7940 (space=SB, bytes=131072, tag=Some("h_got1_arena_95")) in I-10559
Core 0 deadlocked waiting for tile slot w_y2G_10456 (space=SB, bytes=327680, tag=Some("w_y2G_arena_95")) in I-10625
Core 0 deadlocked waiting for tile slot w_yG1_10344 (space=SB, bytes=327680, tag=Some("w_yG1_arena_95")) in I-10613
Core 0 deadlocked waiting for tile slot w_parts_10446 (space=SB, bytes=327680, tag=Some("w_parts_arena_95")) in I-10619
Core 0 deadlocked waiting for tile slot w_memT_3987 (space=SB, bytes=655360, tag=Some("w_memT_arena_95")) in I-3993
Core 0 deadlocked waiting for tile slot w_mtr_3999 (space=PSUM, bytes=262144, tag=Some("w_mtr_banks_98")) in I-4000
Core 0 deadlocked waiting for tile slot w_mem_4063 (space=SB, bytes=655360, tag=Some("w_mem_arena_95")) in I-4064
Core 0 deadlocked waiting for tile slot w_ring_4734 (space=SB, bytes=1048576, tag=Some("w_ring_arena_95")) in I-4735
Core 0 deadlocked waiting for tile slot w_ring_4734 (space=SB, bytes=1048576, tag=Some("w_ring_arena_95")) in I-4736
(cores stuck: [0]; every core's waits and its program are in check.log)
1 failed
~~~

## Why

In src/whisper/mem.py the change weaves the transposes of piece i + 1 between the matmuls of piece i, inside pe_order, and src/whisper/plan.py gives w.memT bufs=2. That version passed. With one buffer the build deadlocked: the copy into w_memT_3987 waited for the slot held by w_memT_3950, and the transpose of mem.py:39 on w_mtr_3999 waited for the slot held by w_mtr_3988, which that copy reads. Matmuls still to read the older w.memT were written behind that transpose on PE. The runs do not isolate the rest of the change, such as fetch 2 ahead of piece 0, the new spans or the DVE order. Here, transposing a piece after the matmuls of the one before held with one w.memT buffer, while weaving the two held with two and failed with one.

Read before the verdict: src/schedule.py:30-109, src/common/arena.py:1-80, src/hunyuan/plan.py:1-80, src/whisper/plan.py:1-80, src/falcon/plan.py:1-70, src/whisper/attn.py:1-75, docs/trainium-docs/programming-models/02-tile.md:24-68, src/hunyuan/mlp.py:1-70, src/common/exchange.py:1-80, src/common/stream.py:1-60, src/common/order.py:1-50.
